# Will this change to a Trainium2 kernel pass its check?

The kernel runs 3 model parts in a row (w2v, aftf, olmo1) on the 8 cores of one Trainium2 chip. It is written with Tile and Bass and kept as a source tree under src/, which a build step joins into one file. The check builds it, runs it in the instruction-level simulator with the race detector on, and compares the outputs with a reference. The source before the change passes.

## The change

~~~diff
--- a/src/aftf/plan.py
+++ b/src/aftf/plan.py
@@ -6,7 +6,7 @@
     "wq2": (22 * KB, (128, 8, 128), BF16, 6, 10),
     "wk2": (24 * KB, (128, 8, 128), BF16, 6, 10),
     "wv2": (20 * KB, (128, 8, 128), BF16, 6, 10),
-    "wup2": (26 * KB, (128, 8, 512), BF16, 6, 14),
+    "wup2": (26 * KB, (128, 8, 512), BF16, 3, 14),
     "wdn2": (34 * KB, (128, 4, 1024), BF16, 6, 14),
     "wo2": (165 * KB, (128, 8, 1024), BF16, 9, 12),
     "x1_s": (123 * KB + 512, (128, 8, 64), BF16, 8, 10),
@@ -30,7 +30,7 @@
     "bo2": (199 * KB, (64, 1024), BF16, 5, 8),
     "bd2": (201 * KB, (64, 1024), BF16, 5, 15),
     "vec2": (197 * KB + 160, (128, 40), F32, 0, 15),
-    "rows2": (32 * KB + 256, (1, 4992), BF16, 0, 5),
+    "rows2": (34 * KB, (1, 4992), BF16, 0, 5),
     "stg2": (197 * KB + 512, (128, 3, 16), F32, 4, 15),
     "negmax": (198 * KB + 512, (128, 8), F32, 0, 10),
     "bkrow": (198 * KB + 128, (1, 128), BF16, 0, 10),
--- a/src/schedule.py
+++ b/src/schedule.py
@@ -31,14 +31,14 @@
     qkv.zeros(K)
     load_(K, "late_rows", load.late_rows(K) + aftf_load.rows(K))
     K.read_rank()
-    with exchange.round_of(K, 6, "h0_1", "mixA_d", "mixB_d", "hA_d", "pA_d0", "pA_d1"):
+    with exchange.round_of(K, 5, "h0_1", "mixA_d", "hA_d", "pA_d0", "pA_d1"):
         w2v_enter.rows_first(K)
         gather(K, "h0_1", "h0_s")
         both = attend.Attend(K, (w2v.A, w2v.B))
         rest = qkv.Rest(K, load.project(K) + load.kept(K) + load.up(K) + load.down(K) + load.after(K) + olmo1_load.vectors(K))
         attend.steps(K, both, 12, rest, head=lambda s: w2v_enter.tiles(K, s))
         scatter(K, "mixA_d", "mixA_s")
-        attend.steps(K, both, 3, rest, kept=attend.FLIPS, loads={0: olmo1_load.gate_up(K, "up00", "up01", "gate00"), 2: olmo1_load.gate_up(K, "gate01")})
+        attend.steps(K, both, 3, rest, kept=attend.FLIPS, loads={0: aftf_load.up(K) + olmo1_load.gate_up(K, "up00", "up01")})
         project.matmuls(K, A)
         project.statistics(K, A)
         aftf_load.columns(K)
@@ -51,23 +51,23 @@
         olmo1_load.cast(K)
         fold = olmo1_fold.Fold(K, 0)
         olmo1_fold.steps(K, fold)
-        mlp.run(K, A, range(4), range(4), dve=False, loads=aftf_load.positions(K) + aftf_load.early(K) + aftf_load.after(K) + aftf_load.up(K))
+        mlp.run(K, A, range(4), range(4), dve=False, loads=olmo1_load.gate_up(K, "gate00", "gate01") + aftf_load.early(K) + aftf_load.positions(K) + aftf_load.after(K))
         scatter(K, "pA_d0", "pA_s0")
         mlp.run(K, A, downs=range(4, 8), dve=False)
         pA = scatter(K, "pA_d1", "pA_s1", later=True)
-        attend.steps(K, both, 6)
-        near.weigh(K)
+        attend.steps(K, both, 6, rest)
         pA()
+    with exchange.round_of(K, 6, "mixB_d", "x1_d", "hB_d", "mix2_d", "h2_d0", "h2_d1"):
         scatter(K, "mixB_d", "mixB_s")
-    with exchange.round_of(K, 5, "x1_d", "hB_d", "mix2_d", "h2_d0", "h2_d1"):
         finish.run(K, A, ("stg2", 0), aftf_load.late(K)[:1])
-        near.flip(K)
         enter.run(K, a["yA"])
         project.columns(K, aftf_groups.ENTER)
         x1 = gather(K, "x1_d", "x1_s", later=True)
         enter.residual(K, a["yA"])
         project.matmuls(K, B)
+        near.weigh(K)
         project.statistics(K, B)
+        near.flip(K)
         project.norm(K, B)
         project.columns(K, B)
         x1()
@@ -88,12 +88,12 @@
         mlp.run(K, B, (3,), (0, 1), dve=False)
     with exchange.round_of(K, 7, "p2_0_d0", "p2_0_d1", "z3_d", "pB_d0", "pB_d1", "y0_root", "y1_root0"):
         stores.send_stripes(K, a["y0_root"], w2v.A.stripes, a["yA"])
-        mlp.run(K, C, range(4), range(4), loads=olmo1_load.gate_up(K, "gate10", "up10"))
+        mlp.run(K, C, range(4), range(4), loads=olmo1_load.gate_up(K, "gate10"))
         scatter(K, "p2_0_d0", "p2_0_s0")
         mlp.run(K, C, downs=range(4, 8))
         scatter(K, "p2_0_d1", "p2_0_s1")
         mlp.run(K, B, downs=(2, 3, 4))
-        finish.run(K, C, ("stg2", 2), olmo1_load.gate_up(K, "gate11"))
+        finish.run(K, C, ("stg2", 2), olmo1_load.gate_up(K, "up10", "gate11"))
         olmo1_enter.run(K, a["y2"])
         mlp.run(K, B, downs=(5, 6))
         olmo1_enter.columns(K)
@@ -101,31 +101,35 @@
         mlp.run(K, B, downs=(7,))
         mlp.run(K, D, range(4))
         tables.load(K, ACTF.Silu)
-        olmo1_fold.steps(K, olmo1_fold.Fold(K, 1))
+        fold = olmo1_fold.Fold(K, 1)
+        olmo1_fold.steps(K, fold, 9)
         z3()
         scatter(K, "pB_d0", "pB_s0")
         scatter(K, "pB_d1", "pB_s1")
         stores.send_rows(K, a["y1_root0"], a["y2"][0:32, :])
-        for q in range(2):
-            gateup.quarter(K, q, () if q else olmo1_load.down(K, "dn00", "dn01", "dn10", "dn11"))
+        gateup.quarter(K, 0, olmo1_load.down(K, "dn00", "dn01", "dn10", "dn11"))
+        olmo1_fold.steps(K, fold, 4)
+        gateup.quarter(K, 1)
+        olmo1_fold.steps(K, fold)
+        finish.run(K, B)
     names = ("p2_1_d0", "p2_1_d1", "p3_d0", "p3_d1", "y0_root", "y1_root1", "y2_root0", "y2_root1")
     with exchange.round_of(K, 8, *names):
-        for q in range(2, 4):
-            gateup.quarter(K, q)
+        stores.send_stripes(K, a["y0_root"], w2v.B.stripes, a["yB"])
+        gateup.quarter(K, 2)
+        gateup.quarter(K, 3)
         down.residual(K)
         stores.store(K, *stores.stripe_moves(K, a["y0_root"], w2v.A.stripes), (K.outs[1][0:256, :], a["y1_root0"][:, :]))
         mlp.run(K, D, downs=range(8))
         scatter(K, "p2_1_d0", "p2_1_s0")
         scatter(K, "p2_1_d1", "p2_1_s1")
-        finish.run(K, B)
-        stores.send_stripes(K, a["y0_root"], w2v.B.stripes, a["yB"])
+        stores.store(K, *stores.stripe_moves(K, a["y0_root"], w2v.B.stripes))
         for c in range(4):
             down.part(K, c)
             if c > 1:
                 scatter(K, f"p3_d{c - 2}", f"p3_s{c - 2}")
-        stores.store(K, *stores.stripe_moves(K, a["y0_root"], w2v.B.stripes))
-        finish.run(K, D)
-        stores.send_rows(K, a["y1_root1"], a["y2"][32:64, :])
+            if c == 2:
+                finish.run(K, D)
+                stores.send_rows(K, a["y1_root1"], a["y2"][32:64, :])
         down.total(K, 0)
         stores.send_rows(K, a["y2_root0"], a["y3_0"][:, :])
         down.total(K, 1)
--- a/src/w2v/qkv.py
+++ b/src/w2v/qkv.py
@@ -39,7 +39,7 @@
     return cols.rearrange("p (i two) -> p i two", two=2)[:, :, odd]
 class Rest:
     CHUNKS = {2: (2, 1), 3: (2, 1), 4: (2, 1), 5: (2, 1), 8: (1, 1), 9: (1, 0), 12: (0, 1), 13: (0, 1), 14: (0, 1)}
-    WARM = {0: 3, 1: 7, 6: 2, 7: 2}
+    WARM = {0: 3, 1: 7, 6: 2, 7: 2, 20: 3, 21: 3, 22: 3, 23: 2}
     NEEDS = (5, 10, 11, 15)
     def __init__(self, K, loads):
         self.K, self.h0, self.h1, self.marks, self.loads = K, K.A["h0_0"], K.A["h0_1"], [], loads
@@ -53,7 +53,7 @@
         if not place and i in self.NEEDS:
             s.pe.wait(*self.marks)
         if place == 2 and i in self.WARM:
-            bank = 7 if 5 < i < 12 else 5
+            bank = 7 if i > 5 else 5
             s.pe.wait(*self.free[bank])
             warm.matmuls(K, K.A.bank(bank), self.WARM[i])
             s.last(s.pe, K.A["ident"], K.A.pair[bank // 2])
~~~

## Review

The change moves rows2, lets wup2 start at phase 3, shifts loads and moves mixB_d from one round to the next. What do the phases and offsets in src/aftf/plan.py place beside rows2 and wup2?

~~~text
$ cat -n src/aftf/plan.py | sed -n '1,80p'
1	from src.common.types import BF16, F32
2	KB = 1024
3	PLAN = {
4	    "pos": (42 * KB, (128, 4, 512), BF16, 6, 9),
5	    "nearT": (156 * KB + 256, (128, 1280), BF16, 8, 10),
6	    "wq2": (22 * KB, (128, 8, 128), BF16, 6, 10),
7	    "wk2": (24 * KB, (128, 8, 128), BF16, 6, 10),
8	    "wv2": (20 * KB, (128, 8, 128), BF16, 6, 10),
9	    "wup2": (26 * KB, (128, 8, 512), BF16, 6, 14),
10	    "wdn2": (34 * KB, (128, 4, 1024), BF16, 6, 14),
11	    "wo2": (165 * KB, (128, 8, 1024), BF16, 9, 12),
12	    "x1_s": (123 * KB + 512, (128, 8, 64), BF16, 8, 10),
13	    "x1_d": (135 * KB, (128, 8, 512), BF16, 7, 10),
14	    "heT": (62 * KB, (128, 512), BF16, 10, 10),
15	    "hvT": (63 * KB, (128, 512), BF16, 10, 10),
16	    "sig": (64 * KB, (128, 512), BF16, 10, 10),
17	    "heN": (65 * KB, (128, 4, 128), BF16, 10, 10),
18	    "hvN": (66 * KB, (128, 4, 128), BF16, 10, 10),
19	    "rden": (114 * KB, (128, 512), F32, 10, 10),
20	    "mix2_s": (119 * KB, (128, 8, 64), BF16, 10, 12),
21	    "mix2_d": (120 * KB, (128, 8, 64), BF16, 10, 12),
22	    "xC": (110 * KB, (64, 1024), F32, 8, 15),
23	    "zg2": (205 * KB, (64, 1024), BF16, 8, 15),
24	    **{f"h2_s{h}": (124 * KB + 512 + 512 * h, (128, 8, 32), BF16, 12, 14) for h in range(2)},
25	    **{f"h2_d{h}": ((127 + 4 * h) * KB, (128, 8, 256), BF16, 10, 14) for h in range(2)},
26	    **{f"hid2_{h}": ((155 + 2 * h) * KB, (128, 4, 256), BF16, 14, 14) for h in range(2)},
27	    **{f"p2_{h}_s{j}": ((165 + 8 * h + 2 * j) * KB, (128, 8, 128), BF16, 14, 15) for h in range(2) for j in range(2)},
28	    **{f"p2_{h}_d{j}": ((169 + 8 * h + 2 * j) * KB, (128, 8, 128), BF16, 13, 15) for h in range(2) for j in range(2)},
29	    "y2": (42 * KB, (64, 1024), BF16, 15, 17),
30	    "bo2": (199 * KB, (64, 1024), BF16, 5, 8),
31	    "bd2": (201 * KB, (64, 1024), BF16, 5, 15),
32	    "vec2": (197 * KB + 160, (128, 40), F32, 0, 15),
33	    "rows2": (32 * KB + 256, (1, 4992), BF16, 0, 5),
34	    "stg2": (197 * KB + 512, (128, 3, 16), F32, 4, 15),
35	    "negmax": (198 * KB + 512, (128, 8), F32, 0, 10),
36	    "bkrow": (198 * KB + 128, (1, 128), BF16, 0, 10),
37	}
~~~

Which steps stand in which round of src/schedule.py before the change, and in what order are loads, scatters and gathers issued?

~~~text
$ cat -n src/schedule.py | sed -n '1,80p'
1	from src.aftf import enter, mix, near
2	from src.aftf import groups as aftf_groups
3	from src.aftf import load as aftf_load
4	from src.aftf import plan as aftf_plan
5	from src.common import arena, consts, exchange, finish, mlp, project, stores, tables
6	from src.common.context import Kernel
7	from src.common.types import ACTF
8	from src.olmo1 import down, gateup
9	from src.olmo1 import enter as olmo1_enter
10	from src.olmo1 import fold as olmo1_fold
11	from src.olmo1 import load as olmo1_load
12	from src.olmo1 import plan as olmo1_plan
13	from src.w2v import attend, load, qkv
14	from src.w2v import enter as w2v_enter
15	from src.w2v import config as w2v
16	from src.w2v import plan as w2v_plan
17	from src.w2v.groups import GROUP
18	PLAN = {**consts.PLAN, **w2v_plan.PLAN, **aftf_plan.PLAN, **olmo1_plan.PLAN}
19	def run(tc, ins, outs):
20	    nc = tc.nc
21	    with nc.sbuf_tensor("arena", [128, arena.SIZE // 4], arena.F32) as slab:
22	        K = Kernel(tc, ins, outs, arena.Arena(nc, slab, PLAN))
23	        with tc.manual_schedule():
24	            stages(K)
25	def stages(K):
26	    a, load_ = K.A, K.stream.issue
27	    A, B, (C, D), P = GROUP["A"], GROUP["B"], aftf_groups.STRIPES, aftf_groups.PROJECT
28	    load_(K, "first", load.first(K))
29	    load.entered(K)
30	    consts.make(K)
31	    qkv.zeros(K)
32	    load_(K, "late_rows", load.late_rows(K) + aftf_load.rows(K))
33	    K.read_rank()
34	    with exchange.round_of(K, 6, "h0_1", "mixA_d", "mixB_d", "hA_d", "pA_d0", "pA_d1"):
35	        w2v_enter.rows_first(K)
36	        gather(K, "h0_1", "h0_s")
37	        both = attend.Attend(K, (w2v.A, w2v.B))
38	        rest = qkv.Rest(K, load.project(K) + load.kept(K) + load.up(K) + load.down(K) + load.after(K) + olmo1_load.vectors(K))
39	        attend.steps(K, both, 12, rest, head=lambda s: w2v_enter.tiles(K, s))
40	        scatter(K, "mixA_d", "mixA_s")
41	        attend.steps(K, both, 3, rest, kept=attend.FLIPS, loads={0: olmo1_load.gate_up(K, "up00", "up01", "gate00"), 2: olmo1_load.gate_up(K, "gate01")})
42	        project.matmuls(K, A)
43	        project.statistics(K, A)
44	        aftf_load.columns(K)
45	        project.norm(K, A)
46	        project.columns(K, A)
47	        gather(K, "hA_d", "hA_s")
48	        attend.steps(K, both, 5, rest)
49	        project.bias(K, A)
50	        tables.load(K, ACTF.Gelu_apprx_tanh)
51	        olmo1_load.cast(K)
52	        fold = olmo1_fold.Fold(K, 0)
53	        olmo1_fold.steps(K, fold)
54	        mlp.run(K, A, range(4), range(4), dve=False, loads=aftf_load.positions(K) + aftf_load.early(K) + aftf_load.after(K) + aftf_load.up(K))
55	        scatter(K, "pA_d0", "pA_s0")
56	        mlp.run(K, A, downs=range(4, 8), dve=False)
57	        pA = scatter(K, "pA_d1", "pA_s1", later=True)
58	        attend.steps(K, both, 6)
59	        near.weigh(K)
60	        pA()
61	        scatter(K, "mixB_d", "mixB_s")
62	    with exchange.round_of(K, 5, "x1_d", "hB_d", "mix2_d", "h2_d0", "h2_d1"):
63	        finish.run(K, A, ("stg2", 0), aftf_load.late(K)[:1])
64	        near.flip(K)
65	        enter.run(K, a["yA"])
66	        project.columns(K, aftf_groups.ENTER)
67	        x1 = gather(K, "x1_d", "x1_s", later=True)
68	        enter.residual(K, a["yA"])
69	        project.matmuls(K, B)
70	        project.statistics(K, B)
71	        project.norm(K, B)
72	        project.columns(K, B)
73	        x1()
74	        gather(K, "hB_d", "hB_s")
75	        project.bias(K, B)
76	        mix.run(K, aftf_load.late(K)[1:])
77	        scatter(K, "mix2_d", "mix2_s")
78	        tables.load(K, ACTF.Gelu_apprx_tanh)
79	        mlp.run(K, B, (0, 1))
80	        project.matmuls(K, P, aftf_load.down(K) + olmo1_load.gate_up(K, "up11"))
~~~

The plan gives wup2 26 KB to 34 KB from phase 6 (now 3), and rows2 moves to 34 KB, phases 0 to 5; src/schedule.py lines 41 and 54 hold loads that the change moves. Which w2v tensors lie at 26 KB to 44 KB, and in which phases?

~~~text
$ cat -n src/w2v/plan.py | sed -n '1,57p'
1	from src.common.types import BF16, F32
2	KB = 1024
3	PLAN = {
4	    **{f"xt{t}": ((46 + 2 * t) * KB, (128, 1024), BF16, 0, 0) for t in range(5)},
5	    "xe1": (56 * KB, (80, 1024), BF16, 0, 0),
6	    "sq": (147 * KB + 512, (128, 4, 1024), BF16, 0, 0),
7	    "h0_s": (58 * KB, (128, 8, 80), BF16, 0, 1),
8	    "h0_0": (0, (128, 8, 640), BF16, 0, 2),
9	    "h0_1": (10 * KB, (128, 8, 640), BF16, 0, 2),
10	    "wq1": (121 * KB, (128, 8, 128), BF16, 0, 2),
11	    "wk1": (123 * KB, (128, 8, 128), BF16, 0, 2),
12	    "wv1": (125 * KB, (128, 8, 128), BF16, 0, 2),
13	    "vT": (190 * KB, (128, 640), BF16, 1, 2),
14	    "qA": (135 * KB, (128, 512), BF16, 0, 6),
15	    "qB": (136 * KB, (128, 768), BF16, 0, 6),
16	    "kT0": (137 * KB + 512, (128, 1280), BF16, 0, 6),
17	    "kT1": (156 * KB + 256, (128, 1280), BF16, 0, 7),
18	    "v": (140 * KB, (128, 10, 128), BF16, 0, 6),
19	    "p0": (142 * KB + 512, (128, 640), BF16, 2, 6),
20	    "p1": (142 * KB + 1792, (128, 640), BF16, 2, 6),
21	    "p2": (142 * KB + 3072, (128, 640), BF16, 2, 6),
22	    "p3": (142 * KB + 4352, (128, 640), BF16, 2, 6),
23	    **{f"pT{i}": ((181 * KB, 147 * KB + 512)[i // 2] + 4480 * (i % 2), (128, 5, 448), BF16, 2, 6) for i in range(4)},
24	    "wo1": (70 * KB, (128, 8, 1024), BF16, 0, 7),
25	    "wup1": (86 * KB, (128, 8, 512), BF16, 0, 9),
26	    "wdn1": (94 * KB, (128, 4, 1024), BF16, 0, 11),
27	    "xA": (102 * KB, (64, 1024), F32, 0, 8),
28	    "xB": (106 * KB, (96, 1024), F32, 0, 13),
29	    "xAb": (110 * KB, (64, 1024), BF16, 0, 5),
30	    "xBb": (195 * KB, (96, 1024), BF16, 0, 9),
31	    "mixA_s": (114 * KB, (128, 8, 64), BF16, 2, 4),
32	    "mixA_d": (115 * KB, (128, 8, 64), BF16, 0, 4),
33	    "mixB_s": (116 * KB, (128, 8, 96), BF16, 3, 7),
34	    "mixB_d": (117 * KB + 512, (128, 8, 96), BF16, 0, 7),
35	    "hA_s": (121 * KB, (128, 8, 64), BF16, 4, 6),
36	    "hB_s": (122 * KB, (128, 8, 96), BF16, 7, 9),
37	    "hA_d": (127 * KB, (128, 8, 512), BF16, 0, 6),
38	    "hB_d": (143 * KB, (128, 8, 768), BF16, 7, 9),
39	    "hidA": (159 * KB, (128, 4, 512), BF16, 6, 6),
40	    "hidB": (159 * KB, (128, 4, 768), BF16, 9, 11),
41	    **{f"pA_s{h}": (165 * KB + 4096 * h, (128, 8, 256), BF16, 6, 8) for h in range(2)},
42	    **{f"pA_d{h}": (173 * KB + 4096 * h, (128, 8, 256), BF16, 0, 8) for h in range(2)},
43	    **{f"pB_s{h}": (181 * KB + 6144 * h, (128, 8, 384), BF16, 11, 13) for h in range(2)},
44	    **{f"pB_d{h}": (143 * KB + 6144 * h, (128, 8, 384), BF16, 11, 13) for h in range(2)},
45	    "yA": (193 * KB, (64, 1024), BF16, 8, 10),
46	    "yB": (195 * KB, (96, 1024), BF16, 13, 14),
47	    "rows0": (22 * KB, (1, 2304), BF16, 0, 0),
48	    "rows1": (27 * KB, (1, 2688), BF16, 0, 1),
49	    "vec0": (198 * KB + 576, (128, 18), F32, 0, 2),
50	    "vec1": (197 * KB, (128, 40), F32, 0, 13),
51	    "bo1": (66 * KB, (1, 1024), BF16, 0, 7),
52	    "bd1": (68 * KB, (96, 1024), BF16, 0, 13),
53	    "st1": (62 * KB + 512, (128, 6, 16), F32, 0, 1),
54	    "stg1": (197 * KB + 768, (128, 2, 16), F32, 4, 13),
55	    "att1": (63 * KB, (128, 22, 4), F32, 2, 6),
56	    "zg": (64 * KB, (96, 1024), BF16, 4, 7),
57	}
~~~

In src/w2v/plan.py rows0 (22 KB, 4608 bytes) and rows1 (27 KB, 5376 bytes) end in phase 0 and 1, before phase 3. Which olmo1 tensors, gate and up halves above all, share 20 KB to 62 KB, and in which phases?

~~~text
$ cat -n src/olmo1/plan.py | sed -n '1,27p'
1	from src.common.types import BF16, F32
2	KB = 1024
3	AT = {"gate00": 0, "gate01": 8, "up00": 46, "up01": 54, "gate10": 16, "gate11": 86, "up10": 8, "up11": 54}
4	SPAN = {"gate00": (3, 15), "up00": (3, 15), "gate01": (3, 6), "up01": (3, 6), "gate10": (13, 16), "up10": (8, 16), "gate11": (13, 16), "up11": (8, 16)}
5	DOWN = {"dn00": (70, 13), "dn01": (78, 13), "dn10": (165, 16), "dn11": (26, 16)}
6	PLAN = {
7	    **{n: (o * KB, (128, 8, 512), BF16, *SPAN[n]) for n, o in AT.items()},
8	    **{n: (o * KB, (128, 2, 2048), BF16, since, 17) for n, (o, since) in DOWN.items()},
9	    **{f"ft0{i}": ((16 + i) * KB, (128, 512), BF16, 6, 12) for i in range(3)},
10	    **{f"ft1{i}": ((102 + i) * KB, (128, 512), BF16, 9, 16) for i in range(3)},
11	    "z3_s": (67 * KB, (128, 8, 32), BF16, 15, 16),
12	    "z3_d": (135 * KB, (128, 8, 256), BF16, 11, 16),
13	    **{f"hid3_s{q}": ((62 + q) * KB, (128, 2, 256), BF16, 16, 17) for q in range(4)},
14	    "sg0": (193 * KB, (128, 256), F32, 16, 16),
15	    "sg1": (194 * KB, (128, 256), F32, 16, 16),
16	    "y1T": (66 * KB, (128, 256), BF16, 15, 17),
17	    "p3_s0": (102 * KB, (128, 8, 384), BF16, 17, 17),
18	    "p3_s1": (114 * KB, (128, 8, 128), BF16, 17, 17),
19	    "p3_d0": (127 * KB, (128, 8, 384), BF16, 16, 17),
20	    "p3_d1": (133 * KB, (128, 8, 128), BF16, 16, 17),
21	    "y3T0": (67 * KB, (128, 384), BF16, 17, 17),
22	    "y3T1": (66 * KB + 512, (128, 128), BF16, 17, 17),
23	    "y3_0": (121 * KB, (32, 1536), BF16, 17, 17),
24	    "y3_1": (124 * KB, (32, 512), BF16, 17, 17),
25	    "vec3": (197 * KB + 320, (128, 16), F32, 0, 15),
26	    "vec3_b": (197 * KB + 384, (128, 16), BF16, 0, 5),
27	}
~~~

What do the phase numbers mean in src/common/arena.py: does an overlap in bytes give a wait, a refusal, or nothing?

~~~text
$ cat -n src/common/arena.py | sed -n '1,29p'
1	from src.common.types import BF16, F32
2	SIZE = 207 * 1024
3	PAIRS = 4
4	ROOT = {"y0_root": [1280, 1024], "y1_root0": [256, 1024], "y1_root1": [256, 1024], "y2_root0": [256, 1536], "y2_root1": [256, 512]}
5	def width(shape, dtype):
6	    n = 4 if dtype == F32 else 2
7	    for d in shape[1:]:
8	        n *= d
9	    return n
10	def check(plan):
11	    rows = [(o, o + width(s, t), a, b, n) for n, (o, s, t, a, b) in plan.items()]
12	    for i, (lo, hi, a, b, n) in enumerate(rows):
13	        assert hi <= SIZE and lo % 32 == 0, f"{n} ends at {hi}"
14	        for lo2, hi2, a2, b2, n2 in rows[:i]:
15	            assert hi <= lo2 or hi2 <= lo or b < a2 or b2 < a, f"{n} and {n2} share bytes in stages {max(a, a2)}..{min(b, b2)}"
16	class Arena:
17	    def __init__(self, nc, slab, plan):
18	        check(plan)
19	        base = nc.lookup_mloc(slab).addr
20	        self.t = {n: nc.alloc_sbuf_tensor_at(n, list(s), t, offset=base + o) for n, (o, s, t, _, _) in plan.items()}
21	        for name, shape in ROOT.items():
22	            self.t[name] = nc.dram_tensor(name, shape, BF16)
23	        self.pair = [nc.alloc_psum_tensor(f"pair{i}", [128, 2, 512], F32) for i in range(PAIRS)]
24	    def __getitem__(self, name):
25	        return self.t[name]
26	    def bank(self, i):
27	        return self.pair[i // 2][:, i % 2, :]
28	    def half(self, i):
29	        return self.pair[i // 2][:, i % 2, :].bitcast(BF16)
~~~

Arena.check asserts that byte overlaps have disjoint stages. When and on what mark does src/common/mlp.py issue its loads list, whose members the change reorders?

~~~text
$ cat -n src/common/mlp.py | sed -n '1,56p'
1	from src.common.section import section
2	from src.common.types import ACTF
3	def chunks(T):
4	    n = 8 if 8 * T <= 512 else 4
5	    return [(r, n) for r in range(0, 8, n)]
6	class Banks:
7	    def __init__(self, K, s):
8	        self.K, self.s, self.i, self.emptied = K, s, 0, []
9	    def take(self, n):
10	        self.s.pe.wait(*self.emptied[-2:-1] if self.i > 1 else ())
11	        self.i += 1
12	        return self.K.A.bank(6 + (self.i - 1) % 2)[:, 0:n]
13	    def give(self, mark):
14	        self.emptied.append(mark)
15	        return mark
16	def up(K, s, p, banks, tiles):
17	    nc, a, T = K.nc, K.A, p.T
18	    h, w, hid = a[p.hd], a[p.wup], a[p.hid]
19	    for j in tiles:
20	        for r0, nr in chunks(T):
21	            ps = banks.take(nr * T)
22	            for k in range(8):
23	                cols = h[:, r0 : r0 + nr, T * k : T * k + T]
24	                mm = nc.tensor.matmul(ps, lhsT=w[:, k, 128 * j : 128 * j + 128], rhs=cols, start=k == 0, stop=k == 7)
25	            s.act.wait(s.pe.tick(mm))
26	            b, out = a[p.vec][:, p.bup + j : p.bup + j + 1], hid[:, j, r0 * T : r0 * T + nr * T]
27	            s.last(s.pe, h, w)
28	            s.last(s.act, hid, a[p.vec], a.pair[3])
29	            banks.give(s.act.tick(nc.scalar.activation(out=out, in_=ps, func=ACTF.Gelu_apprx_tanh, bias=b)))
30	            yield
31	def down(K, s, p, banks, tiles, dve=True):
32	    nc, a, T = K.nc, K.A, p.T
33	    w, hid = a[p.wdn], a[p.hid]
34	    ready = banks.emptied[-1:]
35	    s.pe.wait(*banks.emptied[-2 * len(chunks(T)) : -len(chunks(T))])
36	    for j in tiles:
37	        for r0, nr in chunks(T):
38	            ps = banks.take(nr * T)
39	            for k in range(4):
40	                s.pe.wait(*ready if k == 3 else ())
41	                mm = nc.tensor.matmul(ps, lhsT=w[:, k, 128 * j : 128 * j + 128], rhs=hid[:, k, r0 * T : r0 * T + nr * T], start=k == 0, stop=k == 3)
42	            e, copy = (s.dve, nc.vector.tensor_copy) if dve and banks.i % 2 == 0 else (s.act, nc.scalar.copy)
43	            e.wait(s.pe.tick(mm))
44	            out = a[f"{p.ps}{j // 4}"]
45	            s.last(s.pe, w, hid)
46	            s.last(e, out, a.pair[3])
47	            banks.give(e.tick(copy(out[:, r0 : r0 + nr, T * (j % 4) : T * (j % 4) + T], ps.rearrange("p (s t) -> p s t", t=T))))
48	            yield
49	def run(K, p, ups=(), downs=(), loads=(), dve=True):
50	    a = K.A
51	    with section(K, f"mlp_{p.hid}_{len(ups)}{len(downs)}") as s:
52	        banks = Banks(K, s)
53	        for steps in (up(K, s, p, banks, ups), down(K, s, p, banks, downs, dve)):
54	            for _ in steps:
55	                if banks.i == 1:
56	                    K.stream.put(K, s, loads, (s.pe, 1))
~~~

Which tensors, banks and scratch does src/olmo1/fold.py use per step, since fold 1 is now split in 9, 4 and the rest?

~~~text
$ cat -n src/olmo1/fold.py | sed -n '1,37p'
1	from src.common.section import section
2	from src.common.types import ALU
3	class Fold:
4	    def __init__(self, K, c):
5	        self.K, self.c, self.i, self.scaled, self.added = K, c, 0, [], []
6	        self.todo = [(w, k) for w in ("up", "gate") for k in range(8)]
7	    def into(self, s):
8	        self.s = s
9	    def step(self):
10	        if self.i < len(self.todo):
11	            self.scaled.append(self.scale(*self.todo[self.i]))
12	        if 0 < self.i <= len(self.todo):
13	            self.add(*self.todo[self.i - 1])
14	        self.i += 1
15	    def scale(self, w, k):
16	        s, a, nc = self.s, self.K.A, self.K.nc
17	        high, g, t = a[f"{w}{self.c}1"], a["vec3"], a[f"ft{self.c}{self.i % 3}"]
18	        s.last(s.dve, high, g, t)
19	        s.dve.wait(*self.added[-2:-1])
20	        return s.dve.tick(nc.vector.tensor_scalar(out=t[:, :], in0=high[:, k, :], scalar1=g[:, 8 + k : 9 + k], scalar2=None, op0=ALU.mult))
21	    def add(self, w, k):
22	        s, a, nc = self.s, self.K.A, self.K.nc
23	        low, g, t = a[f"{w}{self.c}0"], a["vec3"], a[f"ft{self.c}{(self.i - 1) % 3}"]
24	        s.dve.wait(self.scaled[self.i - 1])
25	        s.last(s.dve, low, g, t)
26	        w_, gain = low[:, k, :], g[:, k : k + 1]
27	        step = nc.vector.scalar_tensor_tensor(out=w_, in0=w_, scalar=gain, in1=t[:, :], op0=ALU.mult, op1=ALU.add)
28	        self.added.append(s.dve.tick(step))
29	def steps(K, fold, n=None):
30	    left = len(fold.todo) + 1 - fold.i
31	    n = left if n is None else min(n, left)
32	    if not n:
33	        return
34	    with section(K, f"fold{fold.c}{fold.i}") as s:
35	        fold.into(s)
36	        for _ in range(n):
37	            fold.step()
~~~

Hazards: fold 0 at schedule line 53 reads gate00 and gate01 before the mlp at line 54 that now loads them; split fold 1; wup2 placement; steps moved across rounds. Where in src/ do gate_up, gate0 names and fold steps appear, so that no other load of gate00 or gate01 is missed?

~~~text
$ grep -rnE 'gate_up|gate0|gate[^u_]|Fold\(|fold\.steps|"gate' src
src/olmo1/gateup.py:7:    with section(K, f"gateup{q}") as s:
src/olmo1/gateup.py:10:            for i, w in enumerate(("gate", "up")):
src/olmo1/plan.py:3:AT = {"gate00": 0, "gate01": 8, "up00": 46, "up01": 54, "gate10": 16, "gate11": 86, "up10": 8, "up11": 54}
src/olmo1/plan.py:4:SPAN = {"gate00": (3, 15), "up00": (3, 15), "gate01": (3, 6), "up01": (3, 6), "gate10": (13, 16), "up10": (8, 16), "gate11": (13, 16), "up11": (8, 16)}
src/olmo1/fold.py:6:        self.todo = [(w, k) for w in ("up", "gate") for k in range(8)]
src/olmo1/load.py:6:def gate_up(K, *names):
src/schedule.py:41:        attend.steps(K, both, 3, rest, kept=attend.FLIPS, loads={0: olmo1_load.gate_up(K, "up00", "up01", "gate00"), 2: olmo1_load.gate_up(K, "gate01")})
src/schedule.py:52:        fold = olmo1_fold.Fold(K, 0)
src/schedule.py:53:        olmo1_fold.steps(K, fold)
src/schedule.py:80:        project.matmuls(K, P, aftf_load.down(K) + olmo1_load.gate_up(K, "up11"))
src/schedule.py:91:        mlp.run(K, C, range(4), range(4), loads=olmo1_load.gate_up(K, "gate10", "up10"))
src/schedule.py:96:        finish.run(K, C, ("stg2", 2), olmo1_load.gate_up(K, "gate11"))
src/schedule.py:104:        olmo1_fold.steps(K, olmo1_fold.Fold(K, 1))
src/aftf/mix.py:36:        top = s.dve.tick(nc.vector.tensor_reduce(out=m[:, 4:5], in_=k, axis=AX.X, op=ALU.max, negate=True))
src/aftf/mix.py:49:        gate = s.act.tick(nc.scalar.activation(out=sig[:, :], in_=q, func=ACTF.Sigmoid, bias=vec[:, BQ : BQ + 1], scale=1.0))
src/aftf/mix.py:50:        s.dve.wait(part, gate)
src/aftf/near.py:11:            s.act.wait(s.dve.tick(nc.vector.tensor_reduce(out=m[:, t : t + 1], in_=pos[:, t, :], axis=AX.X, op=ALU.max, negate=True)))
src/shards.py:8:SPEC |= {"olmo1_w_gate": COLS, "olmo1_w_up": COLS, "olmo1_w_down": ROWS}
src/w2v/attend.py:71:    top = s.dve.tick(nc.vector.tensor_reduce(out=st[:, 0:1], in_=pair[:, :, 0:320], axis=AX.XY, op=ALU.max, negate=True))
~~~

The grep over src/ shows gate00 and gate01 loaded at src/schedule.py line 41 alone. Which library lines speak of a read of unwritten, uninitialised or overwritten memory?

~~~text
$ grep -rnE '[Uu]ninit|unwritten|never written|not been written|stale|no writer|before.*written|overlapping tensor' lib/concourse
(library or docs, not printed)
~~~

The uninitialised grep pointed to lib/concourse/timeline_sim.py lines 176 and 287. Which lines of the interpreter or Tile name a read whose bytes belong to another tensor?

~~~text
$ grep -rnE 'check_uninitialized_reads|[Rr]ead.*(another|other|wrong|different) (tensor|tile)|owner.*(tensor|tile)|[Rr]ead before|read.*not.*written|without a (writer|write)' lib/concourse
(library or docs, not printed)
~~~

The grep pointed to lib/concourse/bass_interp_rust.pyi lines 453 to 465: there unwritten or foreign bytes raise by default. What exactly counts as such a read?

~~~text
$ cat -n lib/concourse/bass_interp_rust.pyi | sed -n '445,475p'
(library or docs, not printed)
~~~

The gate loads still decide. Does the check report a read of foreign bytes?

## Verdict

1. The change takes gate00 and gate01 out of the attention loads (src/schedule.py line 41) and gives them to mlp.run A (line 54). Fold 0 stays at lines 52 and 53, before it.
2. Fold.todo (src/olmo1/fold.py line 6) covers up and gate, and steps without n runs all of it. Step 8 therefore reads gate01 and step 9 reads and rewrites gate00. Before, line 41 had loaded both. The grep over src/ shows no other load of them.
3. Their bytes, 0 to 16 KB, were last h0_0 (0 to 10 KB) and h0_1 (10 to 20 KB). bass_interp_rust.pyi lines 461 to 463 say that, with check_uninitialized_reads at its default, another tensor's bytes raise. This weighs most and likely fires.
4. rows2 at 34 KB ends at 43.75 KB in stage 5; pos and wdn2 start in 6. wup2 from stage 3 meets rows2 no more: closed.
5. Open, likely harmless: fold 1 split into sections, whose entry waits in Tile were not read, and the queue order of the earlier B send.

Forecast: bad read.

## The check

~~~text
tile_stack_w2v_aftf_olmo1.py: 39 modules, 1467 lines
E   concourse.bass_interp.WorkerFailure: Worker process crashed during simulation: 1 (exit code 1), 2 (exit code 1), 3 (exit code 1), 4 (exit code 1), 5 (exit code 1), 6 (exit code 1), 7 (exit code 1), 8 (exit code 1)
E   Worker 1 raised RuntimeError: Attempt to read data for sbuf tensor timed_kernel/gate01_206 (id: 119) accessed memory that's potentially conflicting with
E     - timed_kernel/h0_0_107 (debug: Some(OpDebugInfo(OpDebugInfoData { op_name: None, tensorizer_id: None, filename: Some("tile_stack_w2v_aftf_olmo1.py"), lineno: Some(423), bass_funcname: Some("common_arena__Arena.__init__"), kernel_name: Some("test_tile_stack_w2v_aftf_olmo1:timed_kernel"), 
E    [len(self.mem_ids) = 154]
E   caused by RuntimeError: in instruction I-1363: OpDebugInfo(OpDebugInfoData { op_name: None, tensorizer_id: None, filename: Some("tile_stack_w2v_aftf_olmo1.py"), lineno: Some(791), bass_funcname: Some("olmo1_fold__Fold.scale"), kernel_name: Some("test_tile_stack_w2v_aftf_olmo1:timed_kernel/fold00"), 
E   (The other workers' errors are in this exception's `raised`, and on stderr.)
1 failed
~~~

## Finding the cause

The check answered yes: fold00, in Fold.scale, reads gate01 over bytes of h0_0. What exact lines stand around fold 0 in the changed src/schedule.py, and which DVE work lies between it and the attention steps?

~~~text
$ cat -n src/schedule.py | sed -n '38,64p'
38	        rest = qkv.Rest(K, load.project(K) + load.kept(K) + load.up(K) + load.down(K) + load.after(K) + olmo1_load.vectors(K))
39	        attend.steps(K, both, 12, rest, head=lambda s: w2v_enter.tiles(K, s))
40	        scatter(K, "mixA_d", "mixA_s")
41	        attend.steps(K, both, 3, rest, kept=attend.FLIPS, loads={0: aftf_load.up(K) + olmo1_load.gate_up(K, "up00", "up01")})
42	        project.matmuls(K, A)
43	        project.statistics(K, A)
44	        aftf_load.columns(K)
45	        project.norm(K, A)
46	        project.columns(K, A)
47	        gather(K, "hA_d", "hA_s")
48	        attend.steps(K, both, 5, rest)
49	        project.bias(K, A)
50	        tables.load(K, ACTF.Gelu_apprx_tanh)
51	        olmo1_load.cast(K)
52	        fold = olmo1_fold.Fold(K, 0)
53	        olmo1_fold.steps(K, fold)
54	        mlp.run(K, A, range(4), range(4), dve=False, loads=olmo1_load.gate_up(K, "gate00", "gate01") + aftf_load.early(K) + aftf_load.positions(K) + aftf_load.after(K))
55	        scatter(K, "pA_d0", "pA_s0")
56	        mlp.run(K, A, downs=range(4, 8), dve=False)
57	        pA = scatter(K, "pA_d1", "pA_s1", later=True)
58	        attend.steps(K, both, 6, rest)
59	        pA()
60	    with exchange.round_of(K, 6, "mixB_d", "x1_d", "hB_d", "mix2_d", "h2_d0", "h2_d1"):
61	        scatter(K, "mixB_d", "mixB_s")
62	        finish.run(K, A, ("stg2", 0), aftf_load.late(K)[:1])
63	        enter.run(K, a["yA"])
64	        project.columns(K, aftf_groups.ENTER)
~~~

Those lines show fold 0 at lines 52 and 53, the gate loads at line 54, and attention's next DVE work from line 58; mlp.run A has dve=False. Does moving fold 0 behind the loads of line 54 cure the read of gate01?

The message names gate01, read in section fold00 by Fold.scale, over bytes that h0_0 wrote last. gate01 lies at 8 KB to 16 KB and h0_0 at 0 to 10 KB. In changed src/schedule.py line 53 runs all 17 steps of Fold(K, 0); step 8 scales gate01 with k = 0. The load of gate00 and gate01 stands in mlp.run at line 54, after the fold in program order, so the fold has no load of these two to wait for. The change took both names out of the attention loads of line 41 and left the fold in front of their new place. With the fold after that mlp.run, its reads follow the loads, and the gates still load during the MLP, as the change set out to do.

~~~diff
--- a/src/schedule.py
+++ b/src/schedule.py
@@ -49,9 +49,9 @@
         project.bias(K, A)
         tables.load(K, ACTF.Gelu_apprx_tanh)
         olmo1_load.cast(K)
+        mlp.run(K, A, range(4), range(4), dve=False, loads=olmo1_load.gate_up(K, "gate00", "gate01") + aftf_load.early(K) + aftf_load.positions(K) + aftf_load.after(K))
         fold = olmo1_fold.Fold(K, 0)
         olmo1_fold.steps(K, fold)
-        mlp.run(K, A, range(4), range(4), dve=False, loads=olmo1_load.gate_up(K, "gate00", "gate01") + aftf_load.early(K) + aftf_load.positions(K) + aftf_load.after(K))
         scatter(K, "pA_d0", "pA_s0")
         mlp.run(K, A, downs=range(4, 8), dve=False)
         pA = scatter(K, "pA_d1", "pA_s1", later=True)
~~~

The read of gate01 should find the bytes of its own load, and the kernel likely passes. The risk left is the split of fold 1 into three sections, whose first waits must come from Tile.

~~~text
tile_stack_w2v_aftf_olmo1.py: 39 modules, 1467 lines
Relative error of output 0 in the simulator: 3.681e-03
Relative error of output 1 in the simulator: 4.888e-03
Relative error of output 2 in the simulator: 5.938e-03
1 passed
~~~

The fix was run again with one part left out at a time (lines of the changed kernel):
- src/schedule.py:52: needed; without it: E   concourse.bass_interp.WorkerFailure: Worker process crashed during simulation: 1 (exit code 1), 2 (exit code 1), 4 (exit code 1), 5 (exit code 1), 6 (exit code 1), 7 (exit code 1), 8 (exit code 1)
- src/schedule.py:54: needed; without it: E   AssertionError: relative error 1.619007e-01 > 2e-2 in output 2

## Why

In src/schedule.py the change took the loads of gate00 and gate01 out of the attention steps and put them in the first mlp.run of group A, but left the full run of fold 0 just above it. The check stopped in fold00, in Fold.scale, where the read of gate01 (8 KB to 16 KB) conflicted with h0_0 (0 to 10 KB). The patch placed that mlp.run above the fold, and the check passed. With the old mlp.run also kept below the fold, output 2 had a relative error of 1.619007e-01; that run repeated the whole call, so it does not isolate the gate loads.

Fold 0 failed where it stood ahead of the loads of gate00 and gate01; it held where these stood before it in src/schedule.py and were not repeated after it.

Read before the verdict: src/aftf/plan.py:1-80, src/schedule.py:1-80, src/w2v/plan.py:1-57, src/olmo1/plan.py:1-27, src/common/arena.py:1-29, src/common/mlp.py:1-56, src/olmo1/fold.py:1-37, lib/concourse/bass_interp_rust.pyi:445-475.
